# Will this change to a Trainium2 kernel pass its check?

The kernel runs 3 model parts in a row (ditl, mixerb, mamba370) on the 8 cores of one Trainium2 chip. It is written with Tile and Bass and kept as a source tree under src/, which a build step joins into one file. The check builds it, runs it in the instruction-level simulator with the race detector on, and compares the outputs with a reference. The source before the change passes.

## The change

~~~diff
--- a/src/common/setup.py
+++ b/src/common/setup.py
@@ -3,7 +3,7 @@
     ("one", [128, 128], F32), ("id32", [128, 128], F32), ("id", [128, 128], BF16), 
     ("ones", [128, 128], BF16), ("sel", [128, 48], BF16), ("fold32", [128, 32], F32),
     ("blk3", [128, 3, 32], F32), ("blk4", [128, 4, 32], F32), ("blkr", [128, 3, 32], F32), ("mhalf", [128, 4], F32),
-    ("zero", [128, 128], F32), ("mask32", [128, 128], F32), ("mask", [128, 128], BF16), ("junk", [128, 4], F32), ("epsr", [1, 132], F32),
+    ("zero", [128, 128], F32), ("mask32", [128, 128], F32), ("mask", [128, 128], BF16), ("junk", [128, 4], F32), ("heard", [128, 8, 4], F32), ("epsr", [1, 132], F32),
 ]
 def first(k, c):
     t, g, v, p0, d0 = k.t, k.pool, k.dve, c.pool, c.dve
--- a/src/ditl/attention.py
+++ b/src/ditl/attention.py
@@ -1,7 +1,7 @@
 from src.common import exchange
 from src.common.kit import ACT, ALU, AX, bf16, f32
-T_AT, A_AT = (1, 2, 4, 6), (3, 5, 7, 8)
-M_AT, C_AT, X_AT = (1, 2, 3, 4), (7, 8, 11, 12), (10, 14)
+T_AT, A_AT = (1, 2, 6, 8), (5, 7, 9, 10)
+M_AT, C_AT, X_AT = (1, 2, 3, 4), (5, 6, 11, 12), (10, 14)
 T_BANK = (4, 7)
 def scores(k, c, half):
     t, p = k.t, k.pe
@@ -15,7 +15,7 @@
     c.pe += 4
     c.scores = c.pe - 3
 def weigh(k, c, half, between, behind):
-    t, p, v, a0, d0 = k.t, k.pe, k.dve, c.act, c.dve
+    t, p, v, p0, a0, d0 = k.t, k.pe, k.dve, c.pe, c.act, c.dve
     g = lambda n: getattr(t, n + str(half))
     mx, sm, rc, mix, pr, pT = *(g(n) for n in ("mx", "sm", "rc", "mix")), t.pr, t.pT
     def maximum(u):
@@ -59,13 +59,14 @@
     for u in range(4):
         maximum(u)
         exponential(u)
-    c.act, c.dve = a0 + 4, d0 + 4
+    c.act = a0 + 4
+    behind(k, c)
+    transposed(0), transposed(1), copied(0), copied(1)
+    c.pe, c.dve = p0 + 2, d0 + 6
     between(k, c)
-    behind(k, c)
-    p0 = c.pe
-    copied(0), copied(1), normalized(0), copied(2), copied(3), normalized(1)
-    transposed(0), transposed(1), result(0), transposed(2), result(1), transposed(3), result(2), result(3)
-    c.pe, c.dve = p0 + 8, d0 + 14
+    normalized(0), copied(2), copied(3), normalized(1)
+    result(0), transposed(2), result(1), transposed(3), result(2), result(3)
+    c.pe, c.dve = p0 + 10, d0 + 14
     c.bank[0:4] = [(k.ACT, a0 + 1 + u) for u in range(4)]
     c.bank[4], c.bank[7], c.bank[6] = (k.DVE, d0 + C_AT[2]), (k.DVE, d0 + C_AT[3]), (k.DVE, d0 + 14)
 def prepare(k, c, half):
--- a/src/ditl/qkv.py
+++ b/src/ditl/qkv.py
@@ -30,18 +30,20 @@
     c.kT = a0 + 1
     c.bank[K] = (k.ACT, a0 + 1)
     query_bias(k, c, 1, p0 + 2)
-def values(k, c):
+def values(k, c, tiles):
     t, p = k.t, k.pe
-    p.wait_ge(*c.bank[V])
-    wait(k, p, cfg.L_WV)
-    wait(k, p, cfg.L_VB)
-    for tt in range(4):
+    if 0 in tiles:
+        p.wait_ge(*c.bank[V])
+        wait(k, p, cfg.L_WV)
+        wait(k, p, cfg.L_VB)
+    for tt in tiles:
         out = f32(k, V)[:, tt * 128:tt * 128 + 128]
         p.matmul(out, lhsT=t.ones[0:1, :], rhs=t.bv[:], start=tt == 0, stop=False)
         for kk in range(8):
             mm = p.matmul(out, lhsT=t.hT[:, kk, tt * 128:tt * 128 + 128], rhs=t.wv[:, kk, :], start=False, stop=kk == 7 and tt == 3)
-    mm.then_inc(k.PE, 1)
-    c.pe = c.values = c.pe + 1
+    if 3 in tiles:
+        mm.then_inc(k.PE, 1)
+        c.pe = c.values = c.pe + 1
 def copy_values(k, c):
     t = k.t
     k.act.wait_ge(k.PE, c.values)
--- a/src/schedule.py
+++ b/src/schedule.py
@@ -1,4 +1,4 @@
-from src.common import setup, stream, warm
+from src.common import exchange, setup, stream, warm
 from src.common.arena import end_of
 from src.common.exchange import ARRIVED, LEFT
 from src.common.kit import ALU, start_counts
@@ -17,7 +17,7 @@
 R3 = (end_of(R2), dplan.RESULT + mplan.WEIGHTS + bplan.WEIGHTS)
 RB = (R2[0], bplan.ACTS)
 REGIONS = [RA, RL, RT, RO, RF, R0, R1, RM, R2, R3, RB]
-ARRIVALS = ["modA", "modB", "mix1a", "mix1b", "mix0a", "mix0b", "h21", "h20", "rs1a", "rs1b", "rs0a", "rs0b", "y01", "y00",
+ARRIVALS = ["first", "modA", "modB", "mix1a", "mix1b", "mix0a", "mix0b", "h21", "h20", "rs1a", "rs1b", "rs0a", "rs0b", "y01", "y00",
             "th0", "th1", "c0a", "c0b", "c1a", "c1b", "xn0", "xn1", "xT", "ba", "bb", "y2"]
 GATES = ["modA", "mix1b", "h21", "th0"]
 def all_loads(k, pid):
@@ -47,7 +47,7 @@
     load(mcfg.SECOND, len(bundles), "th0")
     mamba(k, c, x)
     e = k.pool
-    for n in ("y01", "y00", "xn1", "y2"):
+    for n in ("first", "y01", "y00", "xn1", "y2"):
         e.wait_ge(getattr(k.X, n), ARRIVED)
     e.wait_ge(k.sent, c.sent)
     e.wait_ge(k.DVE, c.dve)
@@ -61,6 +61,7 @@
 def ditl_front(k, c):
     t = k.t
     setup.first(k, c)
+    exchange.gather_slots(k, c, t.heard[:], t.junk[:], "first")
     setup.rest(k, c)
     mod.silu_cond(k, c)
     norm1.stats_on_act(k, c, 0)
@@ -73,28 +74,28 @@
     k.dve.wait_ge(k.DVE, c.dve)
     mod.send(k, c, t.mineA, t.mA, t.vcolA[:, dcfg.BMA:dcfg.BMA + 2], 4, at, "modA")
     norm1.scale(k, c, 0, g - 1, ALU.add)
-    warm.spin(k, c, 2, 7)
+    warm.spin(k, c, 1, 7)
     norm1.scale(k, c, 1, g)
-    warm.spin(k, c, 2, 7)
+    warm.spin(k, c, 1, 7)
     norm1.stats(k, c, 3)
     norm1.scale(k, c, 2, g + 1)
-    warm.spin(k, c, 3, 7)
     norm1.scale(k, c, 3, g + 2)
     mod.columns(k, c, dcfg.L_VB, t.vrowB[:], t.vcolB[:, 0:22], 5)
     c.vcolB = c.dve
     warm.spin(k, c, 2, 7)
     norm1.modulate(k, c)
     qkv.keys_and_queries(k, c)
+    qkv.values(k, c, (0,))
     attention.scores(k, c, 1)
-    qkv.values(k, c)
-    mod.product(k, c, t.wmB, 4, dcfg.L_WMB, 4)
-    c.mod_read = c.pe
+    qkv.values(k, c, (1, 2, 3))
     attention.weigh(k, c, 1, second_modulation, qkv.copy_values)
 def second_modulation(k, c):
     t = k.t
-    mod.columns(k, c, dcfg.L_WMB, t.vrowB2[:], t.vcolB[:, 22:26], 7)
+    mod.product(k, c, t.wmB, 4, dcfg.L_WMB, 0)
+    c.mod_read = c.pe
+    mod.columns(k, c, dcfg.L_WMB, t.vrowB2[:], t.vcolB[:, 22:26], 1)
     k.dve.wait_ge(k.DVE, c.dve)
-    mod.send(k, c, t.mineB, t.mB, t.vcolB[:, dcfg.BMB:dcfg.BMB + 4], 4, c.mod_read, "modB")
+    mod.send(k, c, t.mineB, t.mB, t.vcolB[:, dcfg.BMB:dcfg.BMB + 4], 0, c.mod_read, "modB")
 def ditl_back(k, c):
     bfold.constants(k, c)
     warm.spin(k, c, 2, 5)
~~~

## Review

The change moves transposes, copies and the second modulation in the attention, splits values, and adds an early gather named first. How does weigh in src/ditl/attention.py order its PE, ACT and DVE steps before the change?

~~~text
$ cat -n src/ditl/attention.py | sed -n '1,80p'
1	from src.common import exchange
2	from src.common.kit import ACT, ALU, AX, bf16, f32
3	T_AT, A_AT = (1, 2, 4, 6), (3, 5, 7, 8)
4	M_AT, C_AT, X_AT = (1, 2, 3, 4), (7, 8, 11, 12), (10, 14)
5	T_BANK = (4, 7)
6	def scores(k, c, half):
7	    t, p = k.t, k.pe
8	    p.wait_ge(k.ACT, c.kT)
9	    p.wait_ge(k.DVE, c.qT)
10	    for u in range(4):
11	        i, hs = u // 2, slice(u % 2 * 64, u % 2 * 64 + 64)
12	        q0 = half * 256 + i * 128
13	        p.wait_ge(*c.bank[u])
14	        p.matmul(f32(k, u), lhsT=t.qT[hs, q0:q0 + 128], rhs=t.kT[hs, :], start=True, stop=True).then_inc(k.PE, 1)
15	    c.pe += 4
16	    c.scores = c.pe - 3
17	def weigh(k, c, half, between, behind):
18	    t, p, v, a0, d0 = k.t, k.pe, k.dve, c.act, c.dve
19	    g = lambda n: getattr(t, n + str(half))
20	    mx, sm, rc, mix, pr, pT = *(g(n) for n in ("mx", "sm", "rc", "mix")), t.pr, t.pT
21	    def maximum(u):
22	        v.wait_ge(k.PE, c.scores + u)
23	        v.tensor_reduce(mx[:, u:u + 1], f32(k, u), AX.X, ALU.max, negate=True).then_inc(k.DVE, 1)
24	    def exponential(u):
25	        k.act.wait_ge(k.DVE, d0 + M_AT[u])
26	        k.act.activation(pr[:, u, :], f32(k, u), ACT.Exp, bias=mx[:, u:u + 1], accum_out=sm[:, u:u + 1]).then_inc(k.ACT, 1)
27	    def transposed(u):
28	        p.wait_ge(k.ACT, a0 + 1 + u)
29	        p.wait_ge(*(c.bank[T_BANK[u]] if u < 2 else (k.DVE, d0 + C_AT[u - 2])))
30	        for kt in range(4):
31	            mm = p.transpose(bf16(k, T_BANK[u % 2])[:, kt * 128:kt * 128 + 128], pr[:, u, kt * 128:kt * 128 + 128], t.id[:])
32	        mm.then_inc(k.PE, 1)
33	    def copied(u):
34	        v.wait_ge(k.PE, p0 + T_AT[u])
35	        if u >= 2:
36	            v.wait_ge(k.PE, p0 + A_AT[u - 2])
37	        v.tensor_copy(pT[:, 0, u % 2].rearrange("p t c -> p (t c)"), bf16(k, T_BANK[u % 2], 512)).then_inc(k.DVE, 1)
38	    def result(u):
39	        if u == 0:
40	            p.wait_ge(k.ACT, c.val)
41	            p.wait_ge(*c.bank[6])
42	        p.wait_ge(k.DVE, d0 + C_AT[u])
43	        if u == 2:
44	            p.wait_ge(k.DVE, d0 + X_AT[0])
45	        hs = slice(u % 2 * 64, u % 2 * 64 + 64)
46	        for kt in range(4):
47	            mm = p.matmul(f32(k, 6)[:, u * 64:u * 64 + 64], lhsT=pT[:, 0, u % 2, kt, :], rhs=t.val[:, kt, hs], start=kt == 0, stop=kt == 3)
48	        mm.then_inc(k.PE, 1)
49	    def normalized(i):
50	        s = slice(2 * i, 2 * i + 2)
51	        v.wait_ge(k.ACT, a0 + 2 * i + 2)
52	        v.reciprocal(rc[:, s], sm[:, s]).then_inc(k.DVE, 1)
53	        v.wait_ge(k.DVE, d0 + X_AT[i] - 1)
54	        v.wait_ge(k.PE, p0 + A_AT[2 * i + 1])
55	        v.tensor_tensor(mix[:, i, :].rearrange("p (h e) -> p h e", h=2), f32(k, 6)[:, i * 128:i * 128 + 128].rearrange("p (h e) -> p h e", h=2),
56	                        rc[:, s].unsqueeze(2).to_broadcast([128, 2, 64]), ALU.mult).then_inc(k.DVE, 1)
57	        k.pool.wait_ge(k.DVE, d0 + X_AT[i])
58	        exchange.scatter_tile(k, c, g("mixR")[:, i, :], mix[:, i, :], f"mix{half}{'ab'[i]}")
59	    for u in range(4):
60	        maximum(u)
61	        exponential(u)
62	    c.act, c.dve = a0 + 4, d0 + 4
63	    between(k, c)
64	    behind(k, c)
65	    p0 = c.pe
66	    copied(0), copied(1), normalized(0), copied(2), copied(3), normalized(1)
67	    transposed(0), transposed(1), result(0), transposed(2), result(1), transposed(3), result(2), result(3)
68	    c.pe, c.dve = p0 + 8, d0 + 14
69	    c.bank[0:4] = [(k.ACT, a0 + 1 + u) for u in range(4)]
70	    c.bank[4], c.bank[7], c.bank[6] = (k.DVE, d0 + C_AT[2]), (k.DVE, d0 + C_AT[3]), (k.DVE, d0 + 14)
71	def prepare(k, c, half):
72	    t, p, v, a0, d0 = k.t, k.pe, k.dve, c.act, c.dve
73	    mx, sm = getattr(t, f"mx{half}"), getattr(t, f"sm{half}")
74	    k.pe.wait_ge(k.ACT, c.qT0)
75	    scores(k, c, half)
76	    for u in range(4):
77	        v.wait_ge(k.PE, c.scores + u)
78	        v.tensor_reduce(mx[:, u:u + 1], f32(k, u), AX.X, ALU.max, negate=True).then_inc(k.DVE, 1)
79	        k.act.wait_ge(k.DVE, d0 + 1 + u)
80	        k.act.activation(t.pr[:, u, :], f32(k, u), ACT.Exp, bias=mx[:, u:u + 1], accum_out=sm[:, u:u + 1]).then_inc(k.ACT, 1)
~~~

Lines 17 to 70 show the order: between, behind, then transposes and copies counted from p0 = c.pe, with copied and normalized on DVE and c.bank set at lines 69 and 70. The second modulation moves from bank 4 to bank 0 and from bank 7 to bank 1. Which waits and increments do product, columns and send in src/ditl/modulation.py put on PE, DVE and the bank list?

~~~text
$ cat -n src/ditl/modulation.py | sed -n '1,70p'
1	from src.common import exchange
2	from src.common.kit import ACT, ALU, bf16, f32
3	from src.common.stream import wait
4	from src.ditl import config as cfg
5	def silu_cond(k, c):
6	    t, p0, a0, d0 = k.t, c.pe, c.act, c.dve
7	    wait(k, k.pe, cfg.L_COND)
8	    k.pe.wait_ge(k.DVE, c.ident)
9	    k.pe.transpose(bf16(k, 5, 8), t.vrowA[:], t.id[:8, :8]).then_inc(k.PE, 1)
10	    k.dve.wait_ge(k.PE, p0 + 1)
11	    k.dve.tensor_copy(t.vcolA[:, 0:8], bf16(k, 5, 8)).then_inc(k.DVE, 1)
12	    cond = t.vcolA[:, cfg.COND:cfg.COND + 8]
13	    k.act.wait_ge(k.DVE, d0 + 1)
14	    k.act.activation(t.sg[:], cond, ACT.Tanh, scale=0.5).then_inc(k.ACT, 1)
15	    k.dve.wait_ge(k.ACT, a0 + 1)
16	    k.dve.tensor_scalar(t.sg[:], t.sg[:], 0.5, 0.5, ALU.mult, ALU.add).then_inc(k.DVE, 1)
17	    k.dve.wait_ge(k.DVE, d0 + 2)
18	    k.dve.tensor_tensor(t.sc[:], t.sg[:], cond, ALU.mult).then_inc(k.DVE, 1)
19	    c.pe, c.act, c.dve = p0 + 1, a0 + 1, d0 + 3
20	    c.sc = d0 + 3
21	    c.bank[5] = (k.DVE, d0 + 1)
22	def columns(k, c, load, src, dst, bank):
23	    n = src.shape[0]
24	    wait(k, k.pe, load)
25	    k.pe.wait_ge(*c.bank[bank])
26	    k.pe.transpose(bf16(k, bank, n), src, k.t.id[:n, :n]).then_inc(k.PE, 1)
27	    k.dve.wait_ge(k.PE, c.pe + 1)
28	    k.dve.tensor_copy(dst, bf16(k, bank, n)).then_inc(k.DVE, 1)
29	    c.pe, c.dve = c.pe + 1, c.dve + 1
30	    c.bank[bank] = (k.DVE, c.dve)
31	def product(k, c, w, n, load, bank):
32	    wait(k, k.pe, load)
33	    k.pe.wait_ge(k.DVE, c.sc)
34	    k.pe.wait_ge(*c.bank[bank])
35	    for m in range(n):
36	        for kk in range(8):
37	            mm = k.pe.matmul(f32(k, bank)[:, m:m + 1], lhsT=w[:, kk, m * 128:m * 128 + 128], rhs=k.t.sc[:, kk:kk + 1], start=kk == 0, stop=kk == 7)
38	    mm.then_inc(k.PE, 1)
39	    c.pe += 1
40	def send(k, c, mine, every, bias, bank, at, name):
41	    n = mine.shape[1]
42	    k.dve.wait_ge(k.PE, at)
43	    k.dve.tensor_tensor(mine[:], f32(k, bank, n), bias, ALU.add).then_inc(k.DVE, 1)
44	    c.dve += 1
45	    c.bank[bank] = (k.DVE, c.dve)
46	    k.pool.wait_ge(k.DVE, c.dve)
47	    exchange.gather_slots(k, c, every[:], mine[:], name)
48	GATE1, GATE1_BIAS, SCALE2, SHIFT2, GATE2, GATE2_BIAS = range(6)
49	def gathered(k, c):
50	    t, v, d0 = k.t, k.dve, c.dve
51	    mB = t.mB[:].rearrange("p r n -> p (r n)")
52	    at = lambda j: mB[:, j:j + 8]
53	    v.wait_ge(k.X.modB, exchange.ARRIVED)
54	    v.wait_ge(k.DVE, c.vcolB)
55	    v.tensor_copy(t.mcols[:, GATE1, :], at(cfg.GATE1)).then_inc(k.DVE, 1)
56	    v.tensor_tensor(t.mcols[:, GATE1_BIAS, :], at(cfg.GATE1), t.vcolB[:, cfg.BO:cfg.BO + 8], ALU.mult).then_inc(k.DVE, 1)
57	    v.tensor_scalar(t.mcols[:, SCALE2, :], at(cfg.SCALE2), 1.0, None, ALU.add).then_inc(k.DVE, 1)
58	    v.tensor_copy(t.mcols[:, SHIFT2, :], at(cfg.SHIFT2)).then_inc(k.DVE, 1)
59	    v.tensor_copy(t.mcols[:, GATE2, :], at(cfg.GATE2)).then_inc(k.DVE, 1)
60	    v.tensor_tensor(t.mcols[:, GATE2_BIAS, :], at(cfg.GATE2), t.vcolB[:, cfg.BDN:cfg.BDN + 8], ALU.mult).then_inc(k.DVE, 1)
61	    v.wait_ge(k.DVE, d0 + 6)
62	    v.tensor_copy(t.mhl[:, 0], t.mcols[:]).then_inc(k.DVE, 1)
63	    v.wait_ge(k.DVE, d0 + 7)
64	    v.tensor_tensor(t.mhl[:, 1], t.mcols[:], t.mhl[:, 0], ALU.subtract).then_inc(k.DVE, 1)
65	    c.dve = c.mcols = d0 + 8
66	def along_rows(k, c, first, bank):
67	    t = k.t
68	    k.pe.wait_ge(k.DVE, c.mcols)
69	    k.pe.wait_ge(*c.bank[bank])
70	    for n in range(2):
~~~

The new call exchange.gather_slots with first uses heard and junk. What does src/common/exchange.py make gather_slots and scatter_tile do, on which queue and semaphores, and how is sent counted?

~~~text
$ cat -n src/common/exchange.py | sed -n '1,80p'
1	ARRIVED = LEFT = 16
2	ROWS = "R (S a) c -> S (R a) c"
3	SPREAD = "R (m a) c -> S (R a) m c"
4	SLOTS = "R p m -> S p R m"
5	def send(k, c, out, src, name, **pattern):
6	    local = getattr(k.L, name, None)
7	    c.sent += 16 * (local is None)
8	    k.pool.remote_dma_broadcast_einops(out, src, remote_sem=getattr(k.X, name), local_sem=local or k.sent, **pattern)
9	def scatter_tile(k, c, out, src, name):
10	    send(k, c, out, src, name, rearrange=ROWS)
11	def spread_rows(k, c, out, src, name):
12	    send(k, c, out, src, name, repeat=SPREAD, sizes={"a": 16})
13	def gather_slots(k, c, out, src, name):
14	    send(k, c, out, src, name, repeat=SLOTS)
~~~

The tiles heard and junk sit in src/common/setup.py. Which lines write junk there, and what do first and rest wait for?

~~~text
$ cat -n src/common/setup.py | sed -n '1,70p'
1	from src.common.kit import ALU, AX, BF16, F32
2	REGION = [
3	    ("one", [128, 128], F32), ("id32", [128, 128], F32), ("id", [128, 128], BF16), 
4	    ("ones", [128, 128], BF16), ("sel", [128, 48], BF16), ("fold32", [128, 32], F32),
5	    ("blk3", [128, 3, 32], F32), ("blk4", [128, 4, 32], F32), ("blkr", [128, 3, 32], F32), ("mhalf", [128, 4], F32),
6	    ("zero", [128, 128], F32), ("mask32", [128, 128], F32), ("mask", [128, 128], BF16), ("junk", [128, 4], F32), ("epsr", [1, 132], F32),
7	]
8	def first(k, c):
9	    t, g, v, p0, d0 = k.t, k.pool, k.dve, c.pool, c.dve
10	    g.memset(t.one[:], 1.0).then_inc(k.POOL, 1)
11	    g.wait_ge(k.POOL, p0 + 1)
12	    g.affine_select(t.id32[:], t.one[:], [[-1, 128]], ALU.is_equal, 0.0, base=0, channel_multiplier=1).then_inc(k.POOL, 1)
13	    g.memset(t.mhalf[:], -0.5).then_inc(k.POOL, 1)
14	    g.memset(t.zero[:], 0.0).then_inc(k.POOL, 1)
15	    g.wait_ge(k.POOL, p0 + 4)
16	    g.tensor_tensor(t.junk[:], t.one[:, :4], t.mhalf[:], ALU.pow).then_inc(k.POOL, 1)
17	    g.affine_select(t.mask32[:], t.zero[:], [[1, 128]], ALU.is_ge, -32768.0, base=0, channel_multiplier=-1).then_inc(k.POOL, 1)
18	    c.pool = c.masked32 = p0 + 6
19	    v.memset(t.ones[:], 1.0).then_inc(k.DVE, 1)
20	    v.wait_ge(k.POOL, p0 + 2)
21	    v.tensor_copy(t.id[:], t.id32[:]).then_inc(k.DVE, 1)
22	    c.dve = c.ident = d0 + 2
23	def rest(k, c):
24	    t, v, d0 = k.t, k.dve, c.dve
25	    v.memset(t.sel[:], 0.0).then_inc(k.DVE, 1)
26	    v.tensor_reduce(t.fold32[:], t.id32[:].rearrange("p (q b) -> p b q", b=32), AX.X, ALU.add).then_inc(k.DVE, 1)
27	    v.memset(t.epsr[:, 0:128], 1.0).then_inc(k.DVE, 1)
28	    for n, value in enumerate((0.0, 1e-6, 0.0)):
29	        v.memset(t.epsr[:, 128 + n:129 + n], value).then_inc(k.DVE, 1)
30	    v.wait_ge(k.DVE, d0 + 2)
31	    v.tensor_tensor(t.sel[:, 16:32], t.fold32[:, 0:16], t.fold32[:, 16:32], ALU.add).then_inc(k.DVE, 1)
32	    rows = t.fold32[:].unsqueeze(1)
33	    v.tensor_scalar(t.blk3[:], rows.to_broadcast([128, 3, 32]), 1.0 / 768, None, ALU.mult).then_inc(k.DVE, 1)
34	    v.tensor_scalar(t.blk4[:], rows.to_broadcast([128, 4, 32]), 1.0 / 1024, None, ALU.mult).then_inc(k.DVE, 1)
35	    v.tensor_scalar(t.blkr[:], rows.to_broadcast([128, 3, 32]), 1.0 / 1024, None, ALU.mult).then_inc(k.DVE, 1)
36	    v.wait_ge(k.DVE, d0 + 10)
37	    v.tensor_scalar(t.blkr[0:32], t.blkr[0:32], 2.0, None, ALU.mult).then_inc(k.DVE, 1)
38	    v.wait_ge(k.POOL, c.masked32)
39	    v.tensor_copy(t.mask[:], t.mask32[:]).then_inc(k.DVE, 1)
40	    c.dve = c.consts = d0 + 12
41	    v.memset(t.pick[:], 0.0).then_inc(k.DVE, 1)
42	    c.dve = c.blank = c.dve + 1
~~~

Hazards: junk is written by Pool (setup line 16, fifth increment) and line 18 shows no wait before the new send; k.sent gains 16; banks 0, 1, 4, 7; the V bank split by scores. Which lines use junk, sent or POOL waits?

~~~text
$ grep -rnE 'junk|\bsent\b|pool\.wait_ge|g\.wait_ge|k\.POOL|heard' src
src/ditl/norm1.py:15:    k.pool.wait_ge(k.DVE, d0 + 4)
src/ditl/norm1.py:16:    k.pool.tensor_tensor(t.rs[:, n:n + 1], t.ve[:, n:n + 1], t.mhalf[:, 0:1], ALU.pow).then_inc(k.POOL, 1)
src/ditl/norm1.py:29:    k.pool.wait_ge(k.DVE, d0 + 2)
src/ditl/norm1.py:30:    k.pool.tensor_tensor(t.rs[:, n:n + 1], t.ve[:, n:n + 1], t.mhalf[:, 0:1], ALU.pow).then_inc(k.POOL, 1)
src/ditl/norm1.py:34:    v.wait_ge(k.POOL, at)
src/ditl/norm2.py:21:    k.pool.wait_ge(k.ACT, c.act)
src/ditl/mlp.py:40:    k.pool.wait_ge(k.ACT, c.act)
src/ditl/mlp.py:41:    k.pool.wait_ge(k.DVE, c.dve)
src/ditl/finish.py:21:    k.pool.wait_ge(k.DVE, c.y0)
src/ditl/attention.py:57:        k.pool.wait_ge(k.DVE, d0 + X_AT[i])
src/ditl/attention.py:116:        k.pool.wait_ge(k.DVE, d0 + 5 + i)
src/ditl/modulation.py:46:    k.pool.wait_ge(k.DVE, c.dve)
src/main.py:25:        k.ld, k.sent, k.end = stream.open_ring(k), tc.alloc_semaphore("sent"), tc.alloc_semaphore("end")
src/mixerb/channel_mlp.py:37:        k.pool.wait_ge(k.ACT, a0 + ROWS_AT[i])
src/mixerb/channel_mlp.py:38:        k.pool.wait_ge(k.DVE, d0 + 2 + i)
src/mixerb/channel_mlp.py:67:    k.pool.wait_ge(k.DVE, c.xn)
src/mixerb/channel_norm.py:19:        k.pool.wait_ge(k.DVE, d + 2)
src/mixerb/channel_norm.py:20:        k.pool.tensor_tensor(crs[:, i:i + 1], cve[:, i:i + 1], t.mhalf[:, 0:1], ALU.pow).then_inc(k.POOL, 1)
src/mixerb/channel_norm.py:22:        v.wait_ge(k.POOL, g0 + 1 + i)
src/mixerb/token_norm.py:9:    k.pool.wait_ge(k.DVE, c.dve)
src/schedule.py:52:    e.wait_ge(k.sent, c.sent)
src/common/kit.py:15:    return SimpleNamespace(pe=0, act=0, dve=0, pool=0, sent=0, bank=[(k.PE, 0)] * 8, rs=[0] * 8)
src/common/setup.py:6:    ("zero", [128, 128], F32), ("mask32", [128, 128], F32), ("mask", [128, 128], BF16), ("junk", [128, 4], F32), ("epsr", [1, 132], F32),
src/common/setup.py:10:    g.memset(t.one[:], 1.0).then_inc(k.POOL, 1)
src/common/setup.py:11:    g.wait_ge(k.POOL, p0 + 1)
src/common/setup.py:12:    g.affine_select(t.id32[:], t.one[:], [[-1, 128]], ALU.is_equal, 0.0, base=0, channel_multiplier=1).then_inc(k.POOL, 1)
src/common/setup.py:13:    g.memset(t.mhalf[:], -0.5).then_inc(k.POOL, 1)
src/common/setup.py:14:    g.memset(t.zero[:], 0.0).then_inc(k.POOL, 1)
src/common/setup.py:15:    g.wait_ge(k.POOL, p0 + 4)
src/common/setup.py:16:    g.tensor_tensor(t.junk[:], t.one[:, :4], t.mhalf[:], ALU.pow).then_inc(k.POOL, 1)
src/common/setup.py:17:    g.affine_select(t.mask32[:], t.zero[:], [[1, 128]], ALU.is_ge, -32768.0, base=0, channel_multiplier=-1).then_inc(k.POOL, 1)
src/common/setup.py:20:    v.wait_ge(k.POOL, p0 + 2)
src/common/setup.py:38:    v.wait_ge(k.POOL, c.masked32)
src/common/ownernorm.py:5:    k.pool.wait_ge(k.DVE, c.dve)
src/common/ownernorm.py:6:    k.pool.tensor_scalar(sums[:, 2:3], sums[:, 0:1], -1.0, None, ALU.mult).then_inc(k.POOL, 1)
src/common/ownernorm.py:15:    p.wait_ge(k.POOL, c.squared[1])
src/common/ownernorm.py:19:    k.pool.wait_ge(k.DVE, c.dve + 1)
src/common/ownernorm.py:20:    k.pool.tensor_tensor(rs, var, k.t.mhalf[:n, 0:1], ALU.pow).then_inc(k.POOL, 1)
src/common/ownernorm.py:27:    v.wait_ge(k.POOL, c.rs[bank])
src/common/exchange.py:7:    c.sent += 16 * (local is None)
(58 lines in all)
~~~

Besides the junk question, values is now split around scores and copy_values is issued before the transposes. What are banks V, K and Q in src/ditl/qkv.py, and which waits and counts do keys_and_queries and copy_values set?

~~~text
$ cat -n src/ditl/qkv.py | sed -n '1,75p'
1	from src.common.kit import ACT, ALU, f32
2	from src.common.stream import wait
3	from src.ditl import config as cfg
4	K, V, Q = 4, 5, 6
5	def query_bias(k, c, half, at):
6	    t = k.t
7	    k.dve.wait_ge(k.PE, at)
8	    k.dve.wait_ge(k.DVE, c.vcolB)
9	    k.dve.tensor_scalar(t.qT[:, half * 256:half * 256 + 256], f32(k, Q, 256), t.vcolB[:, cfg.BQ:cfg.BQ + 1], 0.125, ALU.add, ALU.mult).then_inc(k.DVE, 1)
10	    k.dve.tensor_scalar(t.bq8[:], t.vcolB[:, cfg.BQ:cfg.BQ + 1], 0.125, None, ALU.mult).then_inc(k.DVE, 1)
11	    c.qT, c.bq8 = c.dve + 1, c.dve + 2
12	    c.dve += 2
13	    c.bank[Q] = (k.DVE, c.qT)
14	def keys_and_queries(k, c):
15	    t, p, p0, a0 = k.t, k.pe, c.pe, c.act
16	    p.wait_ge(*c.bank[K])
17	    p.wait_ge(*c.bank[Q])
18	    wait(k, p, cfg.L_WK)
19	    wait(k, p, cfg.L_WQ)
20	    for kk in range(8):
21	        p.wait_ge(k.DVE, c.hT + kk)
22	        mk = p.matmul(f32(k, K), lhsT=t.wk[:, kk, :], rhs=t.hT[:, kk, :], start=kk == 0, stop=kk == 7)
23	        mq = p.matmul(f32(k, Q, 256), lhsT=t.wq[:, kk, :], rhs=t.hT[:, kk, 256:512], start=kk == 0, stop=kk == 7)
24	    mk.then_inc(k.PE, 1)
25	    mq.then_inc(k.PE, 1)
26	    k.act.wait_ge(k.PE, p0 + 1)
27	    k.act.wait_ge(k.DVE, c.vcolB)
28	    k.act.activation(t.kT[:], f32(k, K), ACT.Identity, bias=t.vcolB[:, cfg.BK:cfg.BK + 1]).then_inc(k.ACT, 1)
29	    c.pe, c.act = p0 + 2, a0 + 1
30	    c.kT = a0 + 1
31	    c.bank[K] = (k.ACT, a0 + 1)
32	    query_bias(k, c, 1, p0 + 2)
33	def values(k, c):
34	    t, p = k.t, k.pe
35	    p.wait_ge(*c.bank[V])
36	    wait(k, p, cfg.L_WV)
37	    wait(k, p, cfg.L_VB)
38	    for tt in range(4):
39	        out = f32(k, V)[:, tt * 128:tt * 128 + 128]
40	        p.matmul(out, lhsT=t.ones[0:1, :], rhs=t.bv[:], start=tt == 0, stop=False)
41	        for kk in range(8):
42	            mm = p.matmul(out, lhsT=t.hT[:, kk, tt * 128:tt * 128 + 128], rhs=t.wv[:, kk, :], start=False, stop=kk == 7 and tt == 3)
43	    mm.then_inc(k.PE, 1)
44	    c.pe = c.values = c.pe + 1
45	def copy_values(k, c):
46	    t = k.t
47	    k.act.wait_ge(k.PE, c.values)
48	    k.act.copy(t.val[:].rearrange("p t c -> p (t c)"), f32(k, V)).then_inc(k.ACT, 1)
49	    c.act = c.val = c.act + 1
50	    c.bank[V] = (k.ACT, c.act)
51	def queries(k, c):
52	    t, p = k.t, k.pe
53	    p.wait_ge(*c.bank[Q])
54	    for kk in range(8):
55	        mm = p.matmul(f32(k, Q, 256), lhsT=t.wq[:, kk, :], rhs=t.hT[:, kk, 0:256], start=kk == 0, stop=kk == 7)
56	    mm.then_inc(k.PE, 1)
57	    c.pe += 1
58	    k.act.wait_ge(k.PE, c.pe)
59	    k.act.wait_ge(k.DVE, c.bq8)
60	    k.act.activation(t.qT[:, 0:256], f32(k, Q, 256), ACT.Identity, bias=t.bq8[:], scale=0.125).then_inc(k.ACT, 1)
61	    c.act = c.qT0 = c.act + 1
62	    c.bank[Q] = (k.ACT, c.act)
~~~

The effect of a Pool write followed by a remote send remains open. Which pages or sources in docs describe ordering of a remote DMA after an engine write?

~~~text
$ grep -rnE 'remote_dma|remote DMA|same engine|program order|in order' docs
(library or docs, not printed)
~~~

src/main.py line 25 was pointed to for sent. How does main allocate banks and regions?

~~~text
$ cat -n src/main.py | sed -n '1,70p'
1	from src import schedule
2	from src.common import arena, kit, stream
3	from src.common.exchange import ARRIVED
4	C8 = ("core_a", "core_b", "hbm")
5	def input_shard_spec():
6	    cols, rows, vec = (None, C8), (C8, None), (C8,)
7	    spec = {}
8	    for n in ("q", "k", "v"):
9	        spec["ditl_w_" + n], spec["ditl_b_" + n] = cols, vec
10	    spec |= {"ditl_w_up": cols, "ditl_b_up": vec, "ditl_w_down": rows}
11	    for b in "01":
12	        spec |= {f"mixerb_w_c{b}up": cols, f"mixerb_b_c{b}up": vec, f"mixerb_w_c{b}down": rows}
13	    spec |= {"mamba370_w_z": cols, "mamba370_dt_bias": vec, "mamba370_a_log": vec, "mamba370_skip": vec,
14	             "mamba370_w_dt": cols, "mamba370_g_o": vec, "mamba370_w_o": rows}
15	    return spec
16	def store(nc, dst, full):
17	    dst = dst.rearrange("(i p) (q c) -> p q i c", p=128, c=256)
18	    src = full[:].rearrange("p (q i) c -> p q i c", i=2)
19	    for i in range(2):
20	        nc.sync.dma_start(out=dst[:, :, i, :], in_=src[:, :, i, :])
21	def tile_stack_ditl_mixerb_mamba370_kernel(tc, ins, outs):
22	    nc = tc.nc
23	    with arena.open_arena(nc, schedule.REGIONS) as (t, banks):
24	        k = kit.open_kit(tc, ins, t, banks, schedule.ARRIVALS, schedule.GATES)
25	        k.ld, k.sent, k.end = stream.open_ring(k), tc.alloc_semaphore("sent"), tc.alloc_semaphore("end")
26	        done = {}
27	        with tc.tile_critical(name="layers", done=done):
28	            done.update(schedule.emit(k))
29	        store(nc, outs[0][256:512, :], t.y0f1)
30	        store(nc, outs[0][0:256, :], t.y0f0)
31	        store(nc, outs[1], t.y1f)
32	        store(nc, outs[2], t.y2f)
~~~

The Pool write followed by a send stays open; main.py line 27 puts schedule.emit in one tile_critical, with the stores after it. Which lines of 04-gpsimd-engine.md tell what a Pool instruction or trigger must wait for?

~~~text
$ grep -rnE 'semaphore|then_inc|wait_ge|DMA' docs/trainium-docs/engines/04-gpsimd-engine.md
(library or docs, not printed)
~~~

04-gpsimd-engine.md lines 134 to 143 were pointed to. What do they say of completion order on Pool?

~~~text
$ cat -n docs/trainium-docs/engines/04-gpsimd-engine.md | sed -n '118,150p'
(library or docs, not printed)
~~~

The Pool page says, for raw Bass, that a Pool instruction's completion holds what waits for its semaphore but not the Pool instruction that follows. 02-tile.md line 156 was pointed to for what a remote DMA waits for in a section. Do lines about tile_critical in that page promise a wait before the first send?

~~~text
$ grep -rnE 'tile_critical|remote DMA|fresh=|raw Bass|same engine|add_semaphore' docs/trainium-docs/programming-models/02-tile.md
(library or docs, not printed)
~~~

02-tile.md line 118 gives the answer: Tile puts no waits among the instructions of a tile_critical body, even for two on one engine, so junk is unguarded. The Pool write of junk without a wait before the send stays the one hazard that fires on the read lines. Does the check report it?

## Verdict

1. The change adds a send of junk into heard right after setup.first, splits values, and moves two transposes, two copies and the modulation product inside weigh.
2. PE counts: transposes p0+1, 2, product 3, columns 4, then 5 to 10, matching T_AT and A_AT. DVE: copies d0+5, 6, columns 7, send 8, then 9 to 14, matching C_AT and X_AT. No cycle was found.
3. Banks 0 and 1: PE passes ACT a0+1 and a0+2 in transposed before product and columns write. Attention line 69 drops the later DVE reads, but result(2) waits for d0+10. Bank 5 holds values apart from scores' banks 0 to 3; banks 4 and 7 keep their c.bank waits.
4. k.sent is waited on only at schedule line 52, for the total.
5. The heaviest risk: setup line 16 writes junk on Pool (POOL p0+5). Line 17 follows, and Pool gets no wait between line 16 and the send, since exchange.send adds none. Earlier no send read a Pool-written tile without a wait here. Tile adds none among the instructions of the section's body. The DMA's read of junk is unordered: data race.
6. Open: the detector's own code for Pool to DMA was not seen; likely it reports.

Forecast: data race.

## The check

~~~text
tile_stack_ditl_mixerb_mamba370.py: 37 modules, 1710 lines
E   concourse.bass_interp.WorkerRaceCondition: Worker process crashed during simulation: 1 (exit code 1), 2 (exit code 1), 3 (exit code 1), 4 (exit code 1), 5 (exit code 1), 6 (exit code 1), 7 (exit code 1), 8 (exit code 1)
E   Worker 1 raised bass_rust.RaceCondition: Single-core race (core 0)
E   READ(timed_kernel/junk_117) without proper synchronization with prior op WRITE(timed_kernel/junk_117) which is Pool instruction #10, but this READ is only synchronized with Pool instructions through #9.
E   Prior Instruction I-312 :  PL TensorTensor wait:S[count_pool]>=4 out=[dt.float32@timed_kernel/junk_117_set:[[4, 128], [1, 4]]] in=[dt.float32@timed_kernel/one_104_set:[[128, 128], [1, 4]], dt.float32@timed_kernel/mhalf_113_set:[[4, 128], [1, 4]]] op=AluOpType.pow  update:S[count_pool]++1 layer=timed_kernel
E   Current Instruction I-319 :  PL RemoteDMABroadcastHostgenTriggerAnt out=[dt.float32@timed_kernel/heard_118_set:[[32, 128], [1, 32]]] in=[dt.float32@timed_kernel/junk_117_set:[[4, 128], [1, 4]]] contiguous_bytes=16 remote_sem=105 remote_sem_name=x_first local_sem_update=SyncUpdate(sync_type='semaphore', id=150, ant_name='sent', update_mode='sem-add-imm', update_value=16, update_reg=None) src_stride_d=0 src_stride_i=262144 src_stride_j=0 dst_stride_s=16 dst_stride_i=262144 dst_stride_j=0 dim_i=128 dim_j=1 dst_shared=False cce=0 cce_dtype=0 replica_group_size=8 port_peer_only=False  layer=timed_kernel
E   Prior WRITE AP: PhysicalAccessPattern(ap=[[4, 128], [1, 4]], offset=0, dtype=dt.float32, dynamic_ap_info=None, memref='timed_kernel/junk_117', memsetref='timed_kernel/junk_117_set', shape_register=None, bass_ap=None)
E   Current READ AP: PhysicalAccessPattern(ap=[[4, 128], [1, 4]], offset=0, dtype=dt.float32, dynamic_ap_info=None, memref='timed_kernel/junk_117', memsetref='timed_kernel/junk_117_set', shape_register=None, bass_ap=None)
E   Shadow view of prior WRITE:20
E   Shadow view of current READ:20
E   Prior Instruction Traceback:
E     File "test_sim_stack_ditl_mixerb_mamba370.py", line 1161, in test_tile_stack_ditl_mixerb_mamba370
E       _rtest()
E     File "test_sim_stack_ditl_mixerb_mamba370.py", line 867, in test_tile_stack_ditl_mixerb_mamba370
E       _ret = tile_stack_ditl_mixerb_mamba370_kernel(tc, ins, outs)
E     File "src/main.py:28, in tile_stack_ditl_mixerb_mamba370_kernel
E       done.update(schedule__emit(k))
E     File "src/schedule.py:39, in schedule__emit
E       schedule__ditl_front(k, c)
E     File "src/schedule.py:63, in schedule__ditl_front
E       common_setup__first(k, c)
E     File "src/common/setup.py:16, in common_setup__first
E       g.tensor_tensor(t.junk[:], t.one[:, :4], t.mhalf[:], common_kit__ALU.pow).then_inc(k.POOL, 1)
E   Current Instruction Traceback:
E     File "test_sim_stack_ditl_mixerb_mamba370.py", line 1161, in test_tile_stack_ditl_mixerb_mamba370
E       _rtest()
E     File "test_sim_stack_ditl_mixerb_mamba370.py", line 867, in test_tile_stack_ditl_mixerb_mamba370
E       _ret = tile_stack_ditl_mixerb_mamba370_kernel(tc, ins, outs)
E     File "src/main.py:28, in tile_stack_ditl_mixerb_mamba370_kernel
E       done.update(schedule__emit(k))
E     File "src/schedule.py:39, in schedule__emit
E       schedule__ditl_front(k, c)
E     File "src/schedule.py:64, in schedule__ditl_front
E       common_exchange__gather_slots(k, c, t.heard[:], t.junk[:], "first")
E     File "src/common/exchange.py:14, in common_exchange__gather_slots
E       common_exchange__send(k, c, out, src, name, repeat=common_exchange__SLOTS)
E     File "src/common/exchange.py:8, in common_exchange__send
E       k.pool.remote_dma_broadcast_einops(out, src, remote_sem=getattr(k.X, name), local_sem=local or k.sent, **pattern)
E     File "concourse/bass.py", line 830, in remote_dma_broadcast_einops
E   caused by RuntimeError: in instruction I-319: OpDebugInfo(OpDebugInfoData { op_name: None, tensorizer_id: None, filename: Some("tile_stack_ditl_mixerb_mamba370.py"), lineno: Some(11), bass_funcname: Some("common_exchange__send"), kernel_name: Some("test_tile_stack_ditl_mixerb_mamba370:timed_kernel"), 
E   (The other workers' errors are in this exception's `raised`, and on stderr.)
1 failed
~~~

## Finding the cause

The check answered that junk's read by the send, I-319, is unordered with Pool instruction #10, I-312, on core 0. Does a wait on POOL for the fifth increment, just before the send, make the kernel pass?

The message names a READ of junk by the remote DMA I-319 (x_first) against the WRITE of junk by Pool TensorTensor I-312, which is Pool instruction #10; the read is only synchronized through #9. Setup line 16 issues that write with the fifth POOL increment, line 17 the affine_select with the sixth, and line 18 sets c.pool = p0 + 6. The changed ditl_front then calls exchange.gather_slots on the same engine at once. The last Pool wait before it is line 15's, for p0 + 4. Pool's program order does not make the write complete before the DMA reads, and Tile adds no waits among the instructions of the tile_critical body. The added gather_slots line set it off; waiting for c.pool - 1, which is p0 + 5, covers the write.

~~~diff
--- a/src/schedule.py
+++ b/src/schedule.py
@@ -61,6 +61,7 @@
 def ditl_front(k, c):
     t = k.t
     setup.first(k, c)
+    k.pool.wait_ge(k.POOL, c.pool - 1)
     exchange.gather_slots(k, c, t.heard[:], t.junk[:], "first")
     setup.rest(k, c)
     mod.silu_cond(k, c)
~~~

The race on junk should go away, since the send then follows the fifth POOL increment. The moved transposes, copies and product keep counts and bank waits that were worked through, so the kernel likely passes; a later fault hidden behind this early one is possible but less likely.

~~~text
tile_stack_ditl_mixerb_mamba370.py: 37 modules, 1711 lines
Relative error of output 0 in the simulator: 2.310e-03
Relative error of output 1 in the simulator: 5.169e-03
Relative error of output 2 in the simulator: 6.834e-03
1 passed
~~~

## Why

In src/common/setup.py, line 16 writes junk on Pool with the fifth POOL increment; Pool's last wait before the send, at line 15, is for the fourth. The change made ditl_front in src/schedule.py call exchange.gather_slots right after setup.first, so Pool issued a remote DMA (x_first) that reads junk with no wait covering that write. The first run stopped with RaceCondition on core 0: the read was synchronized with Pool instructions through #9, and the write was #10. The one added line, k.pool.wait_ge(k.POOL, c.pool - 1) before the send, with c.pool equal to p0 + 6, made the check pass with the attention steps left as changed. In these runs, Pool's send of a tile that Pool had written raced with issue order alone between them and held behind a POOL count covering the write.

Read before the verdict: src/ditl/attention.py:1-80, src/ditl/modulation.py:1-70, src/common/exchange.py:1-80, src/common/setup.py:1-70, src/ditl/qkv.py:1-75, src/main.py:1-70, docs/trainium-docs/engines/04-gpsimd-engine.md:118-150.
